# Will this change to a Trainium2 kernel pass its check?

The kernel runs 3 model parts in a row (ditl, santa, persimmon) on the 8 cores of one Trainium2 chip. It is written with Tile and Bass and kept as a source tree under src/, which a build step joins into one file. The check builds it, runs it in the instruction-level simulator with the race detector on, and compares the outputs with a reference. The source before the change passes.

## The change

~~~diff
--- a/src/santa/attend.py
+++ b/src/santa/attend.py
@@ -2,7 +2,7 @@
 from src.common.geometry import P
 from src.santa.config import ATTENTION, HEAD, HEADS
 from src.santa.project import place_keys
-def attend(env, roles, pool, scratch, g):
+def attend(env, roles, pool, scratch, g, fillers=()):
     place_keys(env, roles["work"], g)
     q, k, v = lambda: env["s_q"], lambda: env["s_k"], lambda: env["s_v"]
     shift = attention.diagonal_shift(env, roles["work"], scratch["diag"])
@@ -20,5 +20,5 @@
             out=lambda: rows[:, :, h * HEAD : (h + 1) * HEAD], shift=shift,
             mark=f"s.attn.{g.name}" if last else "", after=after if last else None,
         )
-    yield from attention.pipeline(env, ATTENTION, roles, pool, scratch["w"], [unit(h) for h in range(HEADS)], [])
+    yield from attention.pipeline(env, ATTENTION, roles, pool, scratch["w"], [unit(h) for h in range(HEADS)], fillers)
 
--- a/src/schedule.py
+++ b/src/schedule.py
@@ -1,3 +1,4 @@
+from itertools import chain
 from concourse import mybir
 from src.common import consts
 from src.common.arena import Banks, Slots
@@ -183,17 +184,18 @@
         if name == "b":
             loom.until("d.down.c")
             d_mlp.finish(env, work, pool, self.d["c"])
-        loom.later(f"s.q.{name}", project.queries(env, self.roles["wide"], s))
+        else:
+            loom.later("s.q.a", project.queries(env, self.roles["wide"], s))
     def santa_attention(self, name):
-        env, loom = self.env, self.env.loom
+        env, loom, roles = self.env, self.env.loom, self.roles
         if name == "a":
             env.nc.scalar.preload_act_table_set(EXP_AND_LN)
             s_load.weight(env, "w_up")
+            flips = chain.from_iterable(p_attend.flip_keys(env, roles["work"], c) for c in range(4, SEQS // CHUNK))
+            fillers = {"a": [(("third", 1), project.queries(env, roles["chain"], self.s["b"]))], "b": [(("third", 1), flips)]}
             for g in S_GROUPS:
-                loom.later(f"s.attention.{g.name}", s_attend.attend(env, self.roles, self.pool, self.scratch["s"], g))
-            for c in range(4, SEQS // CHUNK):
-                loom.later("p.keys", p_attend.flip_keys(env, self.roles["work"], c))
-            loom.later("s.fold.up", fold.up_bias(env, self.roles["work"], self.s_columns))
+                loom.later(f"s.attention.{g.name}", s_attend.attend(env, roles, self.pool, self.scratch["s"], g, fillers[g.name]))
+            loom.later("s.fold.up", fold.up_bias(env, roles["work"], self.s_columns))
         loom.until(f"s.attn.{name}")
         env.fill(6)
     def santa_output(self, name):
~~~

## Review

The diff moves the query projection of group b and the key flips from loom.later calls in src/schedule.py into fillers passed to attention.pipeline. This read of lines 30 to 109 of src/schedule.py, above the hunk at line 183, asks how roles, loom names and the stages of group a and b are set up in that file.

~~~text
$ cat -n src/schedule.py | sed -n '30,109p'
30	from src.santa import mlp as s_mlp
31	from src.santa import out as s_out
32	from src.santa.config import COLUMNS as S_COLUMNS
33	from src.santa.config import DOWN_ORDER
34	from src.santa.config import GROUPS as S_GROUPS
35	from src.santa.plan import regions as s_regions
36	from src.traffic import GROUPS as EXCHANGES
37	EXP_AND_LN = "natural_log_exp_and_others"
38	ORDERED = {mybir.EngineType.PE, mybir.EngineType.Activation, mybir.EngineType.DVE, mybir.EngineType.Pool, mybir.EngineType.SP}
39	STAGES = (
40	    "start", "d.mod", "d.attn.a", "d.out.a", "d.attn.b", "d.out.b", "d.attn.c", "d.out.c", "d.down.a", "d.fin.a", "d.down.b",
41	    "d.fin.b", "s.attn.a", "s.out.a", "s.attn.b", "s.out.b", "s.up.a", "s.up.b", "s.down.5", "p.qkv", "p.attn", "p.out", "s.down.2", "end",
42	)
43	def regions():
44	    return consts.regions() + d_regions() + s_regions() + p_regions()
45	class Run:
46	    def __init__(self, env, stack):
47	        self.env, arena = env, env.arena
48	        self.pool = stack.enter_context(env.tc.tile_pool(name="small", bufs=1))
49	        self.roles = {
50	            "s1": Banks(arena, (0, 2), "s1"), "work": Banks(arena, (4, 5), "work"), "pv": Banks(arena, (6,), "pv"),
51	            "wide": Banks(arena, (0, 1, 2, 3), "wide"), "chain": Banks(arena, (7,), "chain"),
52	            "late": Banks(arena, (4, 5, 6, 7), "late"), "values": Banks(arena, (7, 4, 5), "values"),
53	        }
54	        self.roles["s2"] = self.roles["work"]
55	        self.scratch = {
56	            tag: {
57	                "w": Slots(arena, (f"{tag}_w0", f"{tag}_w1")), "diag": Slots(arena, (f"{tag}_diag0", f"{tag}_diag1")),
58	                "mrow": Slots(arena, (f"{tag}_mrow0", f"{tag}_mrow1")),
59	            }
60	            for tag in "ds"
61	        }
62	        self.d_columns, self.s_columns, self.p_columns = (
63	            Columns(table, f"{tag}_rows", f"{tag}_cols") for table, tag in ((D_COLUMNS, "d"), (S_COLUMNS, "s"), (P_COLUMNS, "p"))
64	        )
65	        self.line = Line(env, "line")
66	        self.d = {g.name: g for g in D_GROUPS}
67	        self.s = {g.name: g for g in S_GROUPS}
68	        self.unfinished, self.writes = list(DOWN_ORDER), [((3, 4, 5), 3, 3), ((0, 1), 0, 2), ((2,), 2, 1)]
69	    def steps(self):
70	        env, loom, roles = self.env, self.env.loom, self.roles
71	        yield "start", self.load_first
72	        yield "start", self.first_norm
73	        yield "d.mod", self.modulate
74	        for name in "abc":
75	            yield f"d.attn.{name}", lambda: self.ditl_attention(name)
76	            yield f"d.out.{name}", lambda: self.ditl_output(name)
77	        yield "d.down.a", self.plan_ditl_mlp
78	        for name in "ab":
79	            yield f"d.down.{name}", lambda: (loom.until(f"d.down.{name}"), env.fill(8))
80	            yield f"d.fin.{name}", lambda: self.between_layers(name)
81	        for name in "ab":
82	            yield f"s.attn.{name}", lambda: self.santa_attention(name)
83	            yield f"s.out.{name}", lambda: self.santa_output(name)
84	        yield "s.up.a", lambda: self.santa_up("a")
85	        yield "s.up.b", self.load_after_up
86	        yield "s.up.b", lambda: self.santa_up("b")
87	        yield "s.down.5", self.santa_first_down
88	        yield "p.qkv", self.persimmon_rows
89	        yield "p.attn", self.persimmon_attention
90	        yield "p.out", lambda: loom.until(f"s.down.{DOWN_ORDER[-1]}")
91	        yield "s.down.2", self.santa_last_down
92	    def load_first(self):
93	        env, work = self.env, self.roles["work"]
94	        env.stream, env.traffic = Stream(env), Traffic(env, EXCHANGES)
95	        env.take("d_h1")
96	        for g in D_GROUPS:
97	            d_load.rows(env, g)
98	        consts.load(env)
99	        d_load.condition(env)
100	        d_load.modulation(env)
101	        d_load.mod_bias(env)
102	        d_load.input_weights(env)
103	        self.d_columns.load(env)
104	        d_first.pick(env)
105	    def first_norm(self):
106	        env, work, wide, pool = self.env, self.roles["work"], self.roles["wide"], self.pool
107	        a, b, _ = D_GROUPS
108	        modulation.condition(env, work, pool)
109	        env.nc.scalar.preload_act_table_set(EXP_AND_LN)
~~~

Those lines showed the roles: work is banks 4 and 5, pv bank 6, chain bank 7, s1 banks 0 and 2, values 7, 4, 5. This read follows the second hunk down the file and asks what stands before and after the queries and flips, and what the old order was.

~~~text
$ cat -n src/schedule.py | sed -n '128,207p'
128	        d_attend.begin(env)
129	        for g, m in ((a, 1), (b, 1), (a, 0), (c, 1)):
130	            if g is c:
131	                d_first.flip(env, wide, c)
132	                d_first.own_columns(env, wide)
133	            for _ in d_attend.queries_or_keys(env, work, g, m):
134	                pass
135	        modulation.add_gated_bias(env, pool, env["d_xf"][:], P, 2, columns.of(env, "ditl_b_o"))
136	        consts.load_masks(env)
137	        for cols in (self.s_columns, self.p_columns):
138	            cols.load(env)
139	        env.loom.later("d.attn", d_attend.attend(env, self.roles, pool, self.scratch["d"]))
140	        env.fill(4)
141	        up_bias = columns.of(env, "ditl_b_up")
142	        modulation.bias_through(env, work, bias[:, 3:7], lambda k, m: w_up[:, k, m * P : (m + 1) * P], 4, 3, up_bias)
143	    def ditl_attention(self, name):
144	        env, loom = self.env, self.env.loom
145	        if name == "a":
146	            s_load.weight(env, "w_o")
147	        loom.until(f"d.attn.{name}")
148	        if name == "c":
149	            loom.later("d.up.a", d_mlp.up(env, self.roles["wide"], self.line, self.d["a"]))
150	        env.fill(6)
151	    def ditl_output(self, name):
152	        env, work, g = self.env, self.roles["chain"], self.d[name]
153	        d_out.project_out(env, work, self.pool, g)
154	        d_out.spread(env, work, self.pool, self.d_columns, g)
155	    def plan_ditl_mlp(self):
156	        env, loom, wide, work, s_cols = self.env, self.env.loom, self.roles["wide"], self.roles["work"], self.s_columns
157	        for cols in (s_cols, self.p_columns):
158	            cols.flip(env, work)
159	        fold.vectors(env)
160	        p_load.keys(env)
161	        self.folded = fold.input_weights(env, work, self.pool, s_cols)
162	        loom.later("d.down.a", braid(d_mlp.down(env, wide, self.line, self.d["a"]), self.folded, 2))
163	        loom.later("d.up.b", d_mlp.up(env, wide, self.line, self.d["b"]))
164	        loom.later("d.down.b", d_mlp.down(env, wide, self.line, self.d["b"]))
165	        for name in "c":
166	            loom.later(f"d.up.{name}", d_mlp.up(env, wide, self.line, self.d[name]))
167	            loom.later(f"d.down.{name}", d_mlp.down(env, wide, self.line, self.d[name]))
168	        for c in range(4):
169	            loom.later("p.keys", p_attend.flip_keys(env, work, c))
170	    def between_layers(self, name):
171	        env, loom, work, pool, s = self.env, self.env.loom, self.roles["chain"], self.pool, self.s[name]
172	        if name == "a":
173	            for tile in ("s_k", "s_v", "s_q", "s_xf"):
174	                env.take(tile)
175	            env.nc.gpsimd.memset(env["s_v"][:, :, 128:129], 1.0)
176	        d_mlp.finish(env, work, pool, self.d[name])
177	        env.fill(0.5)
178	        project.spread(env, work, pool, s)
179	        project.residual(env, self.s_columns, s)
180	        if name == "a":
181	            project.bias_diagonals(env)
182	        project.keys_and_values(env, work, s)
183	        if name == "b":
184	            loom.until("d.down.c")
185	            d_mlp.finish(env, work, pool, self.d["c"])
186	        loom.later(f"s.q.{name}", project.queries(env, self.roles["wide"], s))
187	    def santa_attention(self, name):
188	        env, loom = self.env, self.env.loom
189	        if name == "a":
190	            env.nc.scalar.preload_act_table_set(EXP_AND_LN)
191	            s_load.weight(env, "w_up")
192	            for g in S_GROUPS:
193	                loom.later(f"s.attention.{g.name}", s_attend.attend(env, self.roles, self.pool, self.scratch["s"], g))
194	            for c in range(4, SEQS // CHUNK):
195	                loom.later("p.keys", p_attend.flip_keys(env, self.roles["work"], c))
196	            loom.later("s.fold.up", fold.up_bias(env, self.roles["work"], self.s_columns))
197	        loom.until(f"s.attn.{name}")
198	        env.fill(6)
199	    def santa_output(self, name):
200	        env, work, g = self.env, self.roles["chain"], self.s[name]
201	        s_out.project_out(env, work, g)
202	        if name == "b":
203	            env.loom.later("s.up.a", s_mlp.up(env, self.roles["wide"], self.line, self.s["a"]))
204	        s_out.spread(env, work, self.pool, self.s_columns, g)
205	    def santa_up(self, name):
206	        env, loom, late = self.env, self.env.loom, self.roles["late"]
207	        if name == "a":
~~~

The same role lines give s1, s2, pv and chain as separate bank lists, and the diff hands chain to project.queries. This read of src/santa/project.py, which the diff calls, asks which tiles queries reads and writes.

~~~text
$ cat -n src/santa/project.py | sed -n '1,60p'
1	from src.common import exchange
2	from src.common.env import ACT, ALU, BF16
3	from src.common.geometry import P, in_token_order, token_order
4	from src.common.linear import accumulate, features_by_tokens
5	from src.common.norm import column_norm
6	from src.santa.config import EPS, HALF, HEAD, HEADS
7	def spread(env, banks, pool, g):
8	    y, own = env[f"d_y_{g.name}"], env.take(f"s_n1_{g.name}")
9	    column_norm(env, banks, pool, own[:], y[:], y, HALF, g.own, EPS, False)
10	    exchange.gather_columns(env, f"s_h1_{g.name}", own[:])
11	def residual(env, columns, g):
12	    nc, n, x, y = env.nc, g.own, env["s_xf"], env[f"d_y_{g.name}"]
13	    for half in range(2):
14	        ks = slice(half * HALF, (half + 1) * HALF)
15	        bias = columns.of(env, "santa_b_o")[:, ks].unsqueeze(2).to_broadcast([P, HALF, n])
16	        nc.gpsimd.tensor_add(x[:, ks, g.mine], y[:], bias)
17	def keys_and_values(env, banks, g):
18	    nc, n, own, w = env.nc, len(g.tiles), env[f"s_n1_{g.name}"], env["s_w_one"]
19	    kv_own = env.take(f"s_kv_own_{g.name}")
20	    ps = banks.next([g.own, 2, P])
21	    pairs = [(own[:, k, :], w[:, k, 2:4, :].rearrange("p m c -> p (m c)")) for k in range(HALF)]
22	    flat = env["s_kv_bias"][:].rearrange("p m c -> p (m c)")
23	    accumulate(env, ps[:].rearrange("t m c -> t (m c)"), [*pairs, (env["ones"][:, : g.own], flat)])
24	    env.fill(0.2)
25	    nc.vector.tensor_copy(kv_own[:], ps[:])
26	    exchange.gather(env, f"s_kv_in_{g.name}", kv_own[:], "R (j i) m e -> S (R i) j m e", j=n)
27	def place_keys(env, banks, g):
28	    n, kv_in = len(g.tiles), env[f"s_kv_in_{g.name}"]
29	    ps = banks.next([P, n, P], BF16)
30	    for t in range(n):
31	        env.nc.tensor.transpose(ps[:, t, :], kv_in[:, t, 0, :], env["ident"][:])
32	    env.nc.vector.tensor_copy(env["s_k"][:, g.first : g.first + g.cols], ps[:].rearrange("p t c -> p (t c)"))
33	    env.nc.scalar.copy(env["s_v"][:, g.tiles[0] : g.tiles[0] + n, :HEAD], kv_in[:, :, 1, :])
34	def bias_diagonals(env):
35	    diag = env.take("s_kv_bias")
36	    for m in range(2):
37	        env.nc.vector.tensor_scalar(diag[:, m, :], env["ident"][:], env["s_bias"][:, 2 + m : 3 + m], None, ALU.mult)
38	def queries(env, banks, g):
39	    nc, n = env.nc, len(g.tiles)
40	    weight = lambda k, m: env["s_w_one"][:, k, m, :]
41	    def evacuate(m, ps):
42	        out = env["s_q"][:, m, g.first : g.first + g.cols]
43	        nc.scalar.activation(token_order(out, n), in_token_order(ps[:], n), ACT.Identity, bias=env["s_bias"][:, m : m + 1])
44	    yield from features_by_tokens(env, banks, weight, HALF, range(HEADS), lambda k: env[f"s_h1_{g.name}"][:, :, k, :], g.cols, evacuate)
~~~

The diff passes fillers to attention.pipeline with the key ("third", 1). This search over src asks where pipeline and its fillers are defined and which other callers use them, so that the moment at which a filler advances can be read.

~~~text
$ grep -rnE 'fillers|pipeline\(|"third"|flip_keys|p\.keys|s\.q\.' src
src/ditl/attend.py:54:    fillers = [(("third", 0), values(env, roles["values"]))]
src/ditl/attend.py:55:    fillers += [(("first", 2 + 2 * i), queries_or_keys(env, roles["chain"], g, 0)) for i, g in enumerate(GROUPS[1:])]
src/ditl/attend.py:56:    return attention.pipeline(env, ATTENTION, roles, pool, scratch["w"], units, fillers)
src/schedule.py:169:            loom.later("p.keys", p_attend.flip_keys(env, work, c))
src/schedule.py:186:        loom.later(f"s.q.{name}", project.queries(env, self.roles["wide"], s))
src/schedule.py:195:                loom.later("p.keys", p_attend.flip_keys(env, self.roles["work"], c))
src/common/pace.py:17:        self.at = dict.fromkeys(("first", "second", "third", "shift"), (0, 0))
src/common/pace.py:27:            "third": lambda: self.weighted.get(u),
src/common/attention.py:72:def pipeline(env, cfg, roles, pool, slots, units, fillers):
src/common/attention.py:81:        "third": lambda u: blend(env, cfg, roles["pv"], pool, u.w, u), "second": lambda u: weights(env, cfg, roles["s2"], u.w, u),
src/common/attention.py:83:    streams, fillers = {}, list(fillers)
src/common/attention.py:84:    while pace.at["third"][0] < n:
src/common/attention.py:88:        due = any(deadline == (stage, u) for deadline, _ in fillers) and i == 0
src/common/attention.py:89:        if fillers and (due or start > pace.pe + 0.15):
src/common/attention.py:90:            piece = next(fillers[0][1], None)
src/common/attention.py:92:                fillers.pop(0)
src/common/attention.py:104:            if stage == "third":
src/santa/attend.py:23:    yield from attention.pipeline(env, ATTENTION, roles, pool, scratch["w"], [unit(h) for h in range(HEADS)], [])
src/persimmon/attend.py:7:def flip_keys(env, banks, c):
~~~

The search put the filler logic in src/common/attention.py from line 72, with a due test at line 88 and a loop that ends when stage third reaches n. This read asks whether a filler deadline is enforced.

~~~text
$ cat -n src/common/attention.py | sed -n '16,95p'
16	@dataclass
17	class Unit:
18	    tiles: tuple
19	    q1: object
20	    k1: object
21	    q2: object
22	    k2: object
23	    v: object
24	    out: object
25	    shift: object
26	    row: object = None
27	    mark: str = ""
28	    after: object = None
29	    top_type: object = F32
30	def maxima(env, cfg, banks, pool, u):
31	    nc = env.nc
32	    top = pool.tile([P, len(u.tiles)], u.top_type, name="top", bufs=3)
33	    for t, j in enumerate(u.tiles):
34	        seen = cfg.seen(j)
35	        ps = banks.next([P, seen])
36	        for lo in range(0, seen, 512):
37	            hi = min(seen, lo + 512)
38	            masked = cfg.causal and hi == seen
39	            nc.tensor.matmul(ps[:, lo:hi], lhsT=u.q1(t), rhs=u.k1(lo, hi), start=True, stop=not masked)
40	            if masked:
41	                nc.tensor.matmul(ps[:, seen - P : seen], lhsT=env["ident"][:], rhs=env["mask_qk"][:], start=False, stop=True)
42	        nc.vector.tensor_reduce(top[:, t : t + 1], ps[:], axis=mybir.AxisListType.X, op=ALU.max, negate=True)
43	        yield cost(1, seen + P * cfg.causal)
44	    u.top = top
45	def weights(env, cfg, banks, out, u):
46	    nc, n = env.nc, len(u.tiles)
47	    last = u.tiles[-1] + 1 if cfg.causal else cfg.keys // P
48	    for kt in range(last):
49	        skip = sum(1 for j in u.tiles if cfg.causal and j < kt)
50	        lo, cols = skip * P, (n - skip) * P
51	        ps = banks.next([P, cols])
52	        on_diagonal = cfg.causal and kt in u.tiles
53	        nc.tensor.matmul(ps[:], lhsT=u.k2(kt), rhs=u.q2(lo, lo + cols), start=True, stop=u.add is None)
54	        if u.add is not None:
55	            u.add(ps, lo, cols, not on_diagonal)
56	        if on_diagonal:
57	            nc.tensor.matmul(ps[:, :P], lhsT=env["ident"][:], rhs=env["mask_kq"][:], start=False, stop=True)
58	        nc.scalar.activation(out[:, kt, lo : lo + cols], ps[:], ACT.Exp, scale=cfg.scale)
59	        yield cost(1 if u.add is None else 2, cols) + cost(on_diagonal, P)
60	def blend(env, cfg, banks, pool, w, u):
61	    nc = env.nc
62	    ps = banks.next([P, len(u.tiles), cfg.width + 1])
63	    for t, j in enumerate(u.tiles):
64	        last = cfg.seen(j) // P - 1
65	        for kt in range(last + 1):
66	            nc.tensor.matmul(ps[:, t, :], lhsT=w[:, kt, t * P : (t + 1) * P], rhs=u.v(kt), start=kt == 0, stop=kt == last)
67	        yield cost(last + 1, cfg.width + 1)
68	    n = len(u.tiles)
69	    share = pool.tile([P, n], F32, name="share")
70	    nc.vector.reciprocal(share[:], ps[:, :, cfg.width])
71	    nc.vector.tensor_mul(u.out(), ps[:, :, : cfg.width], share[:].unsqueeze(2).to_broadcast([P, n, cfg.width]))
72	def pipeline(env, cfg, roles, pool, slots, units, fillers):
73	    n = len(units)
74	    pace = Pace(
75	        rows={i: [cfg.seen(j) for j in u.tiles] for i, u in enumerate(units)},
76	        second={i: [P * sum(not cfg.causal or j >= kt for j in u.tiles) for kt in range(cfg.seen(u.tiles[-1]) // P)] for i, u in enumerate(units)},
77	        n=n,
78	    )
79	    stages = {
80	        "first": lambda u: maxima(env, cfg, roles["s1"], pool, u), "shift": lambda u: _shift(env, slots, u),
81	        "third": lambda u: blend(env, cfg, roles["pv"], pool, u.w, u), "second": lambda u: weights(env, cfg, roles["s2"], u.w, u),
82	    }
83	    streams, fillers = {}, list(fillers)
84	    while pace.at["third"][0] < n:
85	        starts = {s: pace.ready(s) for s in stages}
86	        start, stage = min((at, k, s) for k, (s, at) in enumerate(starts.items()) if at is not None)[::2]
87	        u, i = pace.at[stage]
88	        due = any(deadline == (stage, u) for deadline, _ in fillers) and i == 0
89	        if fillers and (due or start > pace.pe + 0.15):
90	            piece = next(fillers[0][1], None)
91	            if piece is None:
92	                fillers.pop(0)
93	            else:
94	                pace.pe += piece
95	                yield piece
~~~

The diff's first hunk starts in src/santa/attend.py, where HEADS units are built and the last one carries the mark. This read asks how a unit of a group reads s_q.

~~~text
$ cat -n src/santa/attend.py | sed -n '1,24p'
1	from src.common import attention
2	from src.common.geometry import P
3	from src.santa.config import ATTENTION, HEAD, HEADS
4	from src.santa.project import place_keys
5	def attend(env, roles, pool, scratch, g):
6	    place_keys(env, roles["work"], g)
7	    q, k, v = lambda: env["s_q"], lambda: env["s_k"], lambda: env["s_v"]
8	    shift = attention.diagonal_shift(env, roles["work"], scratch["diag"])
9	    rows = scratch["mrow"].next()
10	    def after():
11	        n = len(g.tiles)
12	        attention.send_rows(env, rows[:, :n, :], f"s_mixed_{g.name}", n)
13	        yield 0.0
14	    def unit(h):
15	        last = h == HEADS - 1
16	        return attention.Unit(
17	            tiles=g.tiles, q1=lambda t: q()[:, h, g.first + t * P : g.first + (t + 1) * P], k1=lambda lo, hi: k()[:, lo:hi],
18	            q2=lambda lo, hi: q()[:, h, g.first + lo : g.first + hi], k2=lambda kt: k()[:, kt * P : (kt + 1) * P],
19	            v=lambda kt: v()[:, kt, : HEAD + 1],
20	            out=lambda: rows[:, :, h * HEAD : (h + 1) * HEAD], shift=shift,
21	            mark=f"s.attn.{g.name}" if last else "", after=after if last else None,
22	        )
23	    yield from attention.pipeline(env, ATTENTION, roles, pool, scratch["w"], [unit(h) for h in range(HEADS)], [])
~~~

The search put flip_keys at src/persimmon/attend.py line 7, called with the work banks. This read asks which tiles it writes, whether it takes or drops any tile, and how many yields it holds open with a bank.

~~~text
$ cat -n src/persimmon/attend.py | sed -n '1,50p'
1	from concourse import mybir
2	from src.common.env import ACT, ALU, BF16, F32
3	from src.common.geometry import P
4	from src.common.linear import cost
5	from src.persimmon.config import BLOCKS, CHUNK, FRAME, SCALE, SEQS
6	X = mybir.AxisListType.X
7	def flip_keys(env, banks, c):
8	    nc, rows, half = env.nc, env[f"p_keys{c}"], CHUNK // 2
9	    cols = env.take(f"p_keys{c}")
10	    halves = [banks.next([P, half, BLOCKS, P], BF16) for _ in range(2)]
11	    for b in range(CHUNK):
12	        for block in range(BLOCKS):
13	            nc.tensor.transpose(halves[b // half][:, b % half, block, :], rows[:, b, block, :], env["ident"][:])
14	    nc.vector.tensor_copy(cols[:, :half, :, :], halves[0][:])
15	    nc.scalar.copy(cols[:, half:, :, :], halves[1][:])
16	    yield cost(CHUNK * BLOCKS, P)
17	def pairs_of_q(env, banks):
18	    nc, out, v_cols = env.nc, env["p_q_pairs"], env.take("p_v_cols")
19	    for block in range(BLOCKS):
20	        at = slice(block * P, (block + 1) * P)
21	        ps = banks.next([P, 2, SEQS], BF16)
22	        nc.tensor.transpose(ps[:, 0, :], env["p_qk"][:, 0, at], env["ident"][:SEQS, :SEQS])
23	        nc.tensor.transpose(ps[:, 1, :], env["p_v_rows"][:, at], env["ident"][:SEQS, :SEQS])
24	        for h in range(2):
25	            rows = slice(64 * h, 64 * h + 64)
26	            nc.vector.tensor_copy(out[rows, block, h, :SEQS], ps[rows, 0, :])
27	        nc.vector.tensor_copy(v_cols[:, block, :], ps[:, 1, :])
28	def scores(env, banks, pool):
29	    nc, q, out = env.nc, env["p_q_pairs"], env["p_s_cols"]
30	    ps = banks.next([P, BLOCKS, 2, FRAME])
31	    for b in range(SEQS):
32	        for block in range(BLOCKS):
33	            keys = env[f"p_keys{b // CHUNK}"][:, b % CHUNK, block, :]
34	            nc.tensor.matmul(ps[:, block, :, b], lhsT=keys, rhs=q[:, block, :, b], start=True, stop=True)
35	    env.fill(0.4)
36	    nc.vector.tensor_copy(out[:, :, :, :SEQS], ps[:, :, :, :SEQS])
37	    prod = pool.tile([SEQS, 4, 64], F32, name="p_prod")
38	    qkv = env["p_qk"]
39	    nc.vector.tensor_mul(prod[:].rearrange("f h e -> f (h e)"), qkv[:, 0, :], qkv[:, 1, :])
40	    rows = pool.tile([SEQS, 4], F32, name="p_new_rows")
41	    nc.vector.tensor_reduce(rows[:], prod[:], axis=X, op=ALU.add)
42	    new = env["p_s_new"]
43	    for h in range(2):
44	        nc.vector.tensor_copy(new[64 * h : 64 * h + SEQS, :], rows[:].rearrange("f (c h) -> f h c", h=2)[:, h, :])
45	def softmax(env, banks, pool):
46	    nc, new = env.nc, env["p_s_new"]
47	    w_rows, w_cols = env.take("p_w_rows"), env.take("p_w_cols")
48	    ps = banks.next([P, BLOCKS, P])
49	    for block in range(BLOCKS):
50	        nc.tensor.transpose(ps[:, block, :], env["p_s_cols"][:, block, :, :].rearrange("s h f -> s (h f)"), env["ident_f32"][:])
~~~

flip_keys at line 9 takes a new p_keys tile inside its body and fills both work banks before one yield; lines 88 to 95 of attention.py advance the fillers before the first piece of a deadline's stage and unit; the read stopped at line 95. This search asks where p_keys, s_h1, s_w_one, s_mrow and s_w0 are placed, and until which stage.

~~~text
$ grep -rnE 'p_keys|s_h1_|s_w_one|_mrow|_w0|s_kv_in|"s_q"|s_bias' src
src/ditl/plan.py:62:    ("d_mrow0", (P, 3, 128), BF16, "start", "d.out.c", 163872),
src/ditl/plan.py:63:    ("d_mrow1", (P, 3, 128), BF16, "start", "d.out.c", 164640),
src/ditl/plan.py:67:    ("d_w0", (P, 8, 384), BF16, "start", "d.out.b", 124928),
src/traffic.py:4:    ("d_h_c", "d_parts_a", "d_parts_b", "s_h1_a", "s_kv_in_a"),
src/traffic.py:5:    ("d_parts_c", "s_h1_b", "s_kv_in_b"),
src/schedule.py:57:                "w": Slots(arena, (f"{tag}_w0", f"{tag}_w1")), "diag": Slots(arena, (f"{tag}_diag0", f"{tag}_diag1")),
src/schedule.py:58:                "mrow": Slots(arena, (f"{tag}_mrow0", f"{tag}_mrow1")),
src/schedule.py:169:            loom.later("p.keys", p_attend.flip_keys(env, work, c))
src/schedule.py:173:            for tile in ("s_k", "s_v", "s_q", "s_xf"):
src/schedule.py:195:                loom.later("p.keys", p_attend.flip_keys(env, self.roles["work"], c))
src/santa/project.py:10:    exchange.gather_columns(env, f"s_h1_{g.name}", own[:])
src/santa/project.py:18:    nc, n, own, w = env.nc, len(g.tiles), env[f"s_n1_{g.name}"], env["s_w_one"]
src/santa/project.py:26:    exchange.gather(env, f"s_kv_in_{g.name}", kv_own[:], "R (j i) m e -> S (R i) j m e", j=n)
src/santa/project.py:28:    n, kv_in = len(g.tiles), env[f"s_kv_in_{g.name}"]
src/santa/project.py:37:        env.nc.vector.tensor_scalar(diag[:, m, :], env["ident"][:], env["s_bias"][:, 2 + m : 3 + m], None, ALU.mult)
src/santa/project.py:40:    weight = lambda k, m: env["s_w_one"][:, k, m, :]
src/santa/project.py:42:        out = env["s_q"][:, m, g.first : g.first + g.cols]
src/santa/project.py:43:        nc.scalar.activation(token_order(out, n), in_token_order(ps[:], n), ACT.Identity, bias=env["s_bias"][:, m : m + 1])
src/santa/project.py:44:    yield from features_by_tokens(env, banks, weight, HALF, range(HEADS), lambda k: env[f"s_h1_{g.name}"][:, :, k, :], g.cols, evacuate)
src/santa/plan.py:9:    ("s_w_one", (P, 8, 4, 128), BF16, "d.down.a", "s.attn.a", 122880),
src/santa/plan.py:10:    ("s_bias", (P, 4), F32, "d.down.a", "s.attn.a", 196832),
src/santa/plan.py:17:    ("s_q", (P, 2, 768), BF16, "d.fin.a", "s.out.a", 38912),
src/santa/plan.py:21:    ("s_kv_in_a", (P, 3, 2, 128), BF16, "d.out.b", "s.attn.a", 161792),
src/santa/plan.py:23:    ("s_h1_a", (P, 8, 8, 48), BF16, "d.out.b", "s.attn.a", 155648),
src/santa/plan.py:31:    ("s_kv_in_b", (P, 3, 2, 128), BF16, "d.fin.a", "s.attn.a", 169472),
src/santa/plan.py:33:    ("s_h1_b", (P, 8, 8, 48), BF16, "d.fin.a", "s.attn.a", 110592),
src/santa/plan.py:43:    ("s_mrow0", (P, 3, 256), BF16, "d.fin.b", "s.up.a", 186880),
src/santa/plan.py:44:    ("s_mrow1", (P, 3, 256), BF16, "d.fin.b", "s.up.a", 188416),
src/santa/plan.py:57:    ("s_w0", (P, 6, 384), BF16, "d.fin.b", "s.attn.b", 180736),
src/santa/fold.py:18:    env.take("s_w_one")
src/santa/fold.py:20:    yield from _through(env, banks, env.take("s_bias")[:], lambda k, m: env["s_w_in"][:, k, m, :], 4, columns, "santa_b_a", env["s_cols"][:, first : first + 4])
src/santa/fold.py:22:        w, one = env["s_w_in"], env["s_w_one"]
src/santa/attend.py:7:    q, k, v = lambda: env["s_q"], lambda: env["s_k"], lambda: env["s_v"]
src/persimmon/plan.py:7:    ("p_keys0", (P, 6, 2, 128), BF16, "d.down.a", "p.attn", 171520),
src/persimmon/plan.py:8:    ("p_keys1", (P, 6, 2, 128), BF16, "d.down.a", "p.attn", 119808),
src/persimmon/plan.py:9:    ("p_keys2", (P, 6, 2, 128), BF16, "d.down.a", "p.attn", 143360),
src/persimmon/plan.py:10:    ("p_keys3", (P, 6, 2, 128), BF16, "d.down.a", "p.attn", 41984),
src/persimmon/plan.py:11:    ("p_keys4", (P, 6, 2, 128), BF16, "d.down.a", "p.attn", 152576),
src/persimmon/plan.py:12:    ("p_keys5", (P, 6, 2, 128), BF16, "d.down.a", "p.attn", 174592),
src/persimmon/plan.py:13:    ("p_keys6", (P, 6, 2, 128), BF16, "d.down.a", "p.attn", 177664),
(46 lines in all)
~~~

s_w_one, s_bias and s_h1_b end at s.attn.a in src/santa/plan.py lines 9, 10 and 33; p_keys4 to p_keys6 keep one address from d.down.a to p.attn. Open hazards: a later tile over those three, w_up above all; pipeline's tail; loom order of the flips. This read asks what starts at s.attn.a and at which address.

~~~text
$ cat -n src/santa/plan.py | sed -n '1,80p'
1	from src.common.arena import Region
2	from src.common.env import BF16, F32
3	from src.common.geometry import P
4	TABLE = (
5	    ("s_rows", (P, 128), BF16, "d.mod", "d.down.a", 169504),
6	    ("s_cols", (P, 108), F32, "d.down.a", "s.out.b", 197888),
7	    ("s_vec_bf", (P, 108), BF16, "d.down.a", "s.attn.b", 199520),
8	    ("s_w_in", (P, 16, 4, 128), BF16, "d.mod", "d.down.a", 24576),
9	    ("s_w_one", (P, 8, 4, 128), BF16, "d.down.a", "s.attn.a", 122880),
10	    ("s_bias", (P, 4), F32, "d.down.a", "s.attn.a", 196832),
11	    ("s_up_bias", (P, 8), F32, "s.out.a", "s.up.b", 194848),
12	    ("s_w_o", (P, 16, 2048), BF16, "d.attn.a", "s.out.b", 45056),
13	    ("s_w_up", (P, 16, 1024), BF16, "s.attn.a", "s.up.b", 0),
14	    ("s_w_down", (P, 8, 2048), BF16, "s.up.b", "p.out", 45056),
15	    ("s_k", (P, 768), BF16, "d.fin.a", "s.out.a", 185344),
16	    ("s_v", (P, 6, 130), BF16, "d.fin.a", "s.out.a", 192512),
17	    ("s_q", (P, 2, 768), BF16, "d.fin.a", "s.out.a", 38912),
18	    ("s_xf", (P, 16, 96), F32, "d.fin.a", "s.down.2", 32768),
19	    ("s_y", (P, 16, 96), BF16, "s.down.5", "s.down.2", 38912),
20	    ("s_kv_own_a", (48, 2, 128), BF16, "d.fin.a", "d.fin.b", 30720),
21	    ("s_kv_in_a", (P, 3, 2, 128), BF16, "d.out.b", "s.attn.a", 161792),
22	    ("s_n1_a", (P, 8, 48), BF16, "d.fin.a", "d.down.b", 31232),
23	    ("s_h1_a", (P, 8, 8, 48), BF16, "d.out.b", "s.attn.a", 155648),
24	    ("s_mixed_a", (48, 8, 256), BF16, "d.fin.b", "s.out.a", 139264),
25	    ("s_xr_a", (P, 16, 48), BF16, "s.out.a", "s.out.a", 112128),
26	    ("s_ht_a", (P, 16, 48), BF16, "s.out.a", "s.attn.b", 110592),
27	    ("s_h_a", (P, 8, 16, 48), BF16, "s.out.a", "s.up.a", 122880),
28	    ("s_hid_a", (P, 8, 384), BF16, "s.out.b", "p.out", 146432),
29	    ("s_yrows0", (48, 2048), BF16, "p.attn", "s.down.2", 28672),
30	    ("s_kv_own_b", (48, 2, 128), BF16, "d.fin.b", "s.out.a", 199744),
31	    ("s_kv_in_b", (P, 3, 2, 128), BF16, "d.fin.a", "s.attn.a", 169472),
32	    ("s_n1_b", (P, 8, 48), BF16, "d.fin.b", "s.out.a", 198592),
33	    ("s_h1_b", (P, 8, 8, 48), BF16, "d.fin.a", "s.attn.a", 110592),
34	    ("s_mixed_b", (48, 8, 256), BF16, "d.fin.b", "s.out.b", 135168),
35	    ("s_xr_b", (P, 16, 48), BF16, "s.out.b", "s.out.b", 40448),
36	    ("s_ht_b", (P, 16, 48), BF16, "s.out.b", "s.up.b", 38912),
37	    ("s_h_b", (P, 8, 16, 48), BF16, "s.out.a", "s.up.b", 155648),
38	    ("s_hid_b", (P, 8, 384), BF16, "s.up.a", "p.qkv", 180736),
39	    ("s_yrows2", (16, 2048), BF16, "s.down.2", "end", 0),
40	    ("s_yrows1", (48, 2048), BF16, "s.down.2", "end", 4096),
41	    ("s_part_0", (P, 8, 16, 16), BF16, "s.down.5", "p.out", 139264),
42	    ("s_part_1", (P, 8, 16, 16), BF16, "s.down.5", "s.down.2", 110592),
43	    ("s_mrow0", (P, 3, 256), BF16, "d.fin.b", "s.up.a", 186880),
44	    ("s_mrow1", (P, 3, 256), BF16, "d.fin.b", "s.up.a", 188416),
45	    ("s_kv_bias", (P, 2, 128), BF16, "d.fin.a", "d.fin.b", 32000),
46	    ("s_mt", (P, 16, 48), BF16, "s.out.a", "s.out.b", 195584),
47	    ("s_parts_0", (P, 8, 16, 16), BF16, "s.up.b", "p.attn", 186880),
48	    ("s_parts_1", (P, 8, 16, 16), BF16, "p.qkv", "s.down.2", 135168),
49	    ("s_parts_2", (P, 8, 16, 16), BF16, "p.attn", "s.down.2", 81920),
50	    ("s_parts_3", (P, 8, 16, 16), BF16, "s.up.b", "p.qkv", 102400),
51	    ("s_parts_4", (P, 8, 16, 16), BF16, "s.up.b", "p.qkv", 106496),
52	    ("s_parts_5", (P, 8, 16, 16), BF16, "s.up.b", "s.down.5", 135168),
53	    ("s_every_3", (P, 3, 2048), BF16, "p.qkv", "p.attn", 155648),
54	    ("s_every_0", (P, 2, 2048), BF16, "p.attn", "s.down.2", 86016),
55	    ("s_every_2", (P, 1, 2048), BF16, "p.attn", "s.down.2", 24576),
56	    ("s_folding", (P, 512), F32, "d.down.a", "d.down.a", 183808),
57	    ("s_w0", (P, 6, 384), BF16, "d.fin.b", "s.attn.b", 180736),
58	    ("s_w1", (P, 6, 384), BF16, "d.fin.b", "s.attn.b", 146432),
59	    ("s_diag0", (P, 3, 128), BF16, "d.fin.b", "s.attn.b", 151040),
60	    ("s_diag1", (P, 3, 128), BF16, "d.fin.b", "s.attn.b", 151808),
61	)
62	def regions():
63	    return [Region(*row) for row in TABLE]
~~~

s_w_up starts at s.attn.a at address 0 and, with 32768 bytes, ends below s_h1_b at 110592; s_k, s_v and s_q end at s.out.a, before s.attn.b. The flips can push attention b later. This read asks whether src/common/arena.py, named in the schedule imports, enforces the stage bounds, and how Banks hands out a bank.

~~~text
$ cat -n src/common/arena.py | sed -n '1,80p'
1	from dataclasses import dataclass
2	from concourse import bass, mybir
3	SBUF_BYTES = 198 * 1024
4	BANK_BYTES = 2048
5	BANKS = 8
6	ALIGN = 32
7	@dataclass(frozen=True)
8	class Region:
9	    name: str
10	    shape: tuple
11	    dtype: object
12	    first: str
13	    last: str
14	    at: int
15	    @property
16	    def bytes(self):
17	        n = mybir.dt.size(self.dtype)
18	        for extent in self.shape[1:]:
19	            n *= extent
20	        return -(-n // ALIGN) * ALIGN
21	def check_plan(regions, stages):
22	    when, placed = {s: i for i, s in enumerate(stages)}, []
23	    for r in regions:
24	        lo, hi, end = when[r.first], when[r.last], r.at + r.bytes
25	        assert lo <= hi and end <= SBUF_BYTES, r
26	        for other, a, b, x, y in placed:
27	            assert other != r.name and not (a < end and r.at < b and x <= hi and lo <= y), f"{r.name} meets {other}"
28	        placed.append((r.name, r.at, end, lo, hi))
29	class Arena:
30	    def __init__(self, tc, stack, regions, stages):
31	        self.regions = {r.name: r for r in regions}
32	        check_plan(regions, stages)
33	        self.when, self.now = {s: i for i, s in enumerate(stages)}, 0
34	        self.strays = set()
35	        self.sbuf = stack.enter_context(tc.tile_pool(name="arena", bufs=1))
36	        self.psum = stack.enter_context(tc.tile_pool(name="banks", bufs=1, space=bass.MemoryType.PSUM))
37	    def enter(self, stage):
38	        assert self.when[stage] >= self.now, f"{stage} comes too late"
39	        self.now = self.when[stage]
40	    def check(self, name):
41	        r = self.regions[name]
42	        if not self.when[r.first] <= self.now <= self.when[r.last]:
43	            stage = next(s for s, i in self.when.items() if i == self.now)
44	            self.strays.add(f"{name} lives {r.first}..{r.last}, used in {stage}")
45	    def take(self, name):
46	        self.check(name)
47	        r = self.regions[name]
48	        return self.sbuf.tile(list(r.shape), r.dtype, name=name, offset=r.at)
49	    def bank(self, first, shape, dtype, name):
50	        return self.psum.tile(shape, dtype, name=name, offset=first * BANK_BYTES)
51	class Banks:
52	    def __init__(self, arena, firsts, name):
53	        self.arena, self.firsts, self.name, self.turn = arena, firsts, name, 0
54	    def next(self, shape, dtype=mybir.dt.float32):
55	        first = self.firsts[self.turn % len(self.firsts)]
56	        self.turn += 1
57	        return self.arena.bank(first, shape, dtype, self.name)
58	class Slots:
59	    def __init__(self, arena, names):
60	        self.arena, self.names, self.turn = arena, names, 0
61	    def next(self, shape=None, dtype=None):
62	        r = self.arena.regions[self.names[self.turn % len(self.names)]]
63	        self.arena.check(r.name)
64	        self.turn += 1
65	        return self.arena.sbuf.tile(list(shape or r.shape), dtype or r.dtype, name=r.name, offset=r.at)
~~~

Arena.check only records a stray name when a tile is used outside its stages, and Banks.next rotates, so the one-bank list chain returns bank 7 every time. Open: whether queries keeps two banks at once, and who acts on strays. This search asks for the code around features_by_tokens, the strays reader, and the loom's until, later and fill.

~~~text
$ grep -rnE 'features_by_tokens|evacuate\(|strays|def (fill|until|later|advance|step)|s_up_bias|for m in (ms|outs|range\(len)|\[banks\.next|def up_bias' src
src/ditl/mlp.py:13:        def evacuate():
src/ditl/mlp.py:22:        def evacuate():
src/ditl/attend.py:4:from src.common.linear import accumulate, cost, features_by_tokens
src/ditl/attend.py:21:    def evacuate(_, ps):
src/ditl/attend.py:26:    return features_by_tokens(env, banks, lambda k, m: env["d_w_qkv"][:, k, m, :], K, (m,), lambda k: env["d_h1"][:, k, cols], g.cols, evacuate)
src/schedule.py:69:    def steps(self):
src/schedule.py:282:    assert not env.arena.strays, "\n".join(sorted(env.arena.strays))
src/common/line.py:22:                    evacuate().then_inc(emptied, 1)
src/common/arena.py:34:        self.strays = set()
src/common/arena.py:44:            self.strays.add(f"{name} lives {r.first}..{r.last}, used in {stage}")
src/common/loom.py:6:    def later(self, scope, work):
src/common/loom.py:20:    def fill(self, us):
src/common/loom.py:25:    def until(self, mark):
src/common/env.py:21:    def fill(self, us):
src/common/linear.py:20:def features_by_tokens(env, banks, weight, k_tiles, m_tiles, act, cols, evacuate):
src/common/linear.py:24:        evacuate(m, ps)
src/santa/mlp.py:13:        ps, bias = banks.next([P, g.cols]), env["s_up_bias"]
src/santa/mlp.py:14:        def evacuate():
src/santa/mlp.py:25:        def evacuate():
src/santa/project.py:4:from src.common.linear import accumulate, features_by_tokens
src/santa/project.py:41:    def evacuate(m, ps):
src/santa/project.py:44:    yield from features_by_tokens(env, banks, weight, HALF, range(HEADS), lambda k: env[f"s_h1_{g.name}"][:, :, k, :], g.cols, evacuate)
src/santa/plan.py:11:    ("s_up_bias", (P, 8), F32, "s.out.a", "s.up.b", 194848),
src/santa/fold.py:28:def up_bias(env, banks, columns):
src/santa/fold.py:30:    yield from _through(env, banks, env.take("s_up_bias")[:], tile, M, columns, "santa_b_m", columns.of(env, "santa_b_up"))
src/persimmon/attend.py:10:    halves = [banks.next([P, half, BLOCKS, P], BF16) for _ in range(2)]
~~~

linear.py shows evacuate(m, ps) at line 24, four lines below its def; that queries holds one bank is likely, the lines between were not printed. schedule.py line 282 asserts that no stray exists. Which fill stands around attention b, with four flips added? This search asks for fills, cost and lookup checks.

~~~text
$ grep -rnE 'env\.fill\(|arena\.check|def cost|return .*(max\(|cols \*|cols\) ?[*/])|\bus\b|def __getitem__|^SEQS|CHUNK =|, CHUNK' src
src/ditl/mlp.py:31:    env.fill(0.5)
src/ditl/mlp.py:37:    env.fill(0.5)
src/ditl/out.py:11:    env.fill(0.4)
src/ditl/out.py:13:    env.fill(1.2)
src/schedule.py:79:            yield f"d.down.{name}", lambda: (loom.until(f"d.down.{name}"), env.fill(8))
src/schedule.py:140:        env.fill(4)
src/schedule.py:150:        env.fill(6)
src/schedule.py:177:        env.fill(0.5)
src/schedule.py:198:        env.fill(6)
src/schedule.py:209:            env.fill(1)
src/schedule.py:212:                env.fill(10)
src/schedule.py:219:        env.fill(1)
src/schedule.py:224:        env.fill(11)
src/schedule.py:234:        env.fill(8.5)
src/schedule.py:237:        env.fill(7.5)
src/schedule.py:251:        env.fill(1)
src/schedule.py:256:        env.fill(5)
src/schedule.py:262:        env.fill(1)
src/schedule.py:264:        env.fill(1)
src/common/pace.py:29:        return None if needs is None else max(self.pe, needs)
src/common/pace.py:30:    def take(self, stage, us, start):
src/common/pace.py:32:        self.pe = start + us
src/common/norm.py:27:    env.fill(0.3)
src/common/norm.py:33:    env.fill(0.12 * k_tiles)
src/common/norm.py:35:    env.fill(0.3)
src/common/warm.py:4:    def warm(us):
src/common/warm.py:6:        for _ in range(max(1, int(us / EACH))):
src/common/arena.py:63:        self.arena.check(r.name)
src/common/loom.py:20:    def fill(self, us):
src/common/loom.py:21:        while us > 0 and self.backlog:
src/common/loom.py:22:            us -= self._piece()
src/common/loom.py:23:        if us > WARM_FROM:
src/common/loom.py:24:            self.warm(us - WARM_FROM / 2)
src/common/env.py:21:    def fill(self, us):
src/common/env.py:22:        self.loom.fill(us)
src/common/env.py:26:    def __getitem__(self, name):
src/common/env.py:27:        self.arena.check(name)
src/common/linear.py:5:def cost(matmuls, columns):
src/common/linear.py:6:    return matmuls * max(LEAST, columns * COLUMN + 0.002)
src/common/attention.py:120:        env.fill(0.2)
(62 lines in all)
~~~

Arena.check runs on each env lookup (env.py lines 26 to 27), and schedule.py line 198 gives 6 us of fill after each s.attn mark. Fills in the santa output code and the value of COLUMN were not printed, so the stage bound of s_q, s_k and s_v stays open. Does the changed kernel pass the check?

## Verdict

1. The change moves queries of group b from the wide banks before attention a to chain bank 7 inside it, and the key flips from after attention b into it.
2. Unfinished queries: attention.py lines 84 to 95 advance the filler before the first piece of stage third of unit 1. The last unit carries the mark. Closed for the deadline; lines 96 to 111 were not read.
3. Bytes: s_w_one, s_bias and s_h1_b live through s.attn.a (santa/plan.py lines 9, 10, 33), and s_w_up ends below 110592. Closed.
4. Banks: s1 has 0 and 2, work 4 and 5, pv 6, chain 7 (schedule.py lines 50 to 51). weights and flip_keys hold no work bank across a yield (attention.py lines 48 to 59, attend.py lines 10 to 16). That queries holds one chain bank at a time is likely; linear.py lines 21 to 23 were not read.
5. p_keys4 to p_keys6 keep their place from d.down.a to p.attn. Closed for those.
6. The greatest risk is open: s_q, s_k and s_v end at s.out.a, lookups are checked, and line 282 asserts no strays. Flips delay the last blend of b. s_up_bias, taken after both the flips and attention b, may start at s.out.a, which suggests that the fills likely reach beyond both. A pass is likely.

Forecast: passes.

## The check

~~~text
tile_stack_ditl_santa_persimmon.py: 41 modules, 1825 lines
Relative error of output 0 in the simulator: 2.259e-03
Relative error of output 1 in the simulator: 4.502e-03
Relative error of output 2 in the simulator: 5.109e-03
1 passed
~~~

## What the pass rests on

The run printed 1 passed with three relative errors below 6e-03, so the changed kernel passes. The bank of the queries was left open because linear.py lines 21 to 23 were not printed. Does features_by_tokens yield while its PSUM tile is half accumulated, and does it take one bank for each m?

~~~text
$ cat -n src/common/linear.py | sed -n '1,40p'
1	from src.common.geometry import P
2	COLUMN = 1 / 1950
3	LEAST = 0.026
4	GRAIN = 0.5
5	def cost(matmuls, columns):
6	    return matmuls * max(LEAST, columns * COLUMN + 0.002)
7	def accumulate(env, ps, pairs):
8	    for _ in accumulating(env, ps, len(pairs), lambda i: pairs[i], 0):
9	        pass
10	def accumulating(env, ps, n, pair, columns):
11	    traced = 0.0
12	    for i in range(n):
13	        lhsT, rhs = pair(i)
14	        env.nc.tensor.matmul(ps, lhsT=lhsT, rhs=rhs, start=i == 0, stop=i == n - 1)
15	        traced += cost(1, columns)
16	        if traced >= GRAIN and i < n - 1:
17	            yield traced
18	            traced = 0.0
19	    yield traced
20	def features_by_tokens(env, banks, weight, k_tiles, m_tiles, act, cols, evacuate):
21	    for m in m_tiles:
22	        ps = banks.next([P, cols])
23	        yield from accumulating(env, ps[:], k_tiles, lambda k: (weight(k, m), act(k)), cols)
24	        evacuate(m, ps)
25	def few_tokens(env, banks, weight, k_tiles, m_tiles, act, n):
26	    ps = banks.next([P, m_tiles, n])
27	    for m in range(m_tiles):
28	        accumulate(env, ps[:, m, :], [(weight(k, m), act(k)) for k in range(k_tiles)])
29	    return ps
30	def add_blocks(env, banks, recv, n):
31	    ps = banks.next([P, n])
32	    accumulate(env, ps[:], [(env["ident"][:], recv[:, r, :]) for r in range(recv.shape[1])])
33	    return ps
~~~

linear.py lines 14 to 18 yield between matmuls of one accumulation once 0.5 us is traced, and line 22 takes one bank for each m, so a queries bank can stay half filled across yields. Which stage pieces does Pace let in between, by the ready times in pace.py?

~~~text
$ cat -n src/common/pace.py | sed -n '1,50p'
1	from dataclasses import dataclass, field
2	HOP = 0.06
3	def dve_max(columns):
4	    return 0.16 + columns / 960
5	def act_exp(columns):
6	    return 0.17 + columns / 1200
7	@dataclass
8	class Pace:
9	    rows: dict
10	    second: dict
11	    n: int
12	    pe: float = 0.0
13	    dve: float = 0.0
14	    act: float = 0.0
15	    slots: dict = field(default_factory=lambda: {"first": [0.0, 0.0], "second": [0.0, 0.0]})
16	    def __post_init__(self):
17	        self.at = dict.fromkeys(("first", "second", "third", "shift"), (0, 0))
18	        self.maxima, self.shifted, self.weighted, self.blended = {}, {}, {}, {-2: 0.0, -1: 0.0}
19	    def ready(self, stage):
20	        u, i = self.at[stage]
21	        if u >= self.n:
22	            return None
23	        needs = {
24	            "first": lambda: self.slots["first"][0],
25	            "shift": lambda: self.maxima.get(u),
26	            "second": lambda: None if u not in self.shifted or u - 2 not in self.blended else max(self.shifted[u], self.slots["second"][0]),
27	            "third": lambda: self.weighted.get(u),
28	        }[stage]()
29	        return None if needs is None else max(self.pe, needs)
30	    def take(self, stage, us, start):
31	        u, i = self.at[stage]
32	        self.pe = start + us
33	        if stage == "first":
34	            self.dve = max(self.dve, self.pe + HOP) + dve_max(self.rows[u][i])
35	            self.slots["first"] = self.slots["first"][1:] + [self.dve]
36	            last = i + 1 == len(self.rows[u])
37	            if last:
38	                self.maxima[u] = self.dve + HOP
39	        elif stage == "shift":
40	            self.act = max(self.act, self.pe + HOP) + 0.47
41	            self.shifted[u], last = self.act + HOP, True
42	        elif stage == "second":
43	            self.act = max(self.act, self.pe + HOP) + act_exp(self.second[u][i])
44	            self.slots["second"] = self.slots["second"][1:] + [self.act]
45	            last = i + 1 == len(self.second[u])
46	            if last:
47	                self.weighted[u] = self.act + HOP
48	        else:
49	            last = i + 1 == len(self.rows[u])
50	            if last:
~~~

The same linear.py lines leave the order after a filler piece to the pipeline loop, whose lines 96 to 111 were not printed before. What does the loop do after a filler yields?

~~~text
$ cat -n src/common/attention.py | sed -n '84,140p'
84	    while pace.at["third"][0] < n:
85	        starts = {s: pace.ready(s) for s in stages}
86	        start, stage = min((at, k, s) for k, (s, at) in enumerate(starts.items()) if at is not None)[::2]
87	        u, i = pace.at[stage]
88	        due = any(deadline == (stage, u) for deadline, _ in fillers) and i == 0
89	        if fillers and (due or start > pace.pe + 0.15):
90	            piece = next(fillers[0][1], None)
91	            if piece is None:
92	                fillers.pop(0)
93	            else:
94	                pace.pe += piece
95	                yield piece
96	            continue
97	        if i == 0:
98	            streams[stage] = stages[stage](units[u])
99	        piece = next(streams[stage])
100	        yield piece
101	        if pace.take(stage, piece, start):
102	            for extra in streams[stage]:
103	                yield extra
104	            if stage == "third":
105	                yield from units[u].after() if units[u].after else ()
106	                if units[u].mark:
107	                    yield units[u].mark
108	def _shift(env, slots, u):
109	    u.w = slots.next()
110	    u.add = u.shift(env, u)
111	    yield 0.3
112	def send_rows(env, rows, name, n):
113	    exchange.scatter(env, name, rows, "R (S i) t f -> S (t i) R f", t=n)
114	def turn_rows(env, banks, out, mixed, n):
115	    blocks = mixed.shape[1]
116	    for b in range(0, blocks, 8):
117	        ps = banks.next([P, 8, n], BF16)
118	        for i in range(8):
119	            env.nc.tensor.transpose(ps[:, i, :], mixed[:, b + i, :], env["ident"][:n, :n])
120	        env.fill(0.2)
121	        copy = env.nc.scalar.copy if b else env.nc.vector.tensor_copy
122	        copy(out[:, b : b + 8, :], ps[:])
123	def diagonal_shift(env, banks, slots):
124	    def shift(env, u):
125	        nc, diag = env.nc, slots.next()
126	        for t in range(len(u.tiles)):
127	            nc.vector.tensor_scalar(diag[:, t, :], env["ident"][:], u.top[:, t : t + 1], None, ALU.mult)
128	        def add(ps, lo, cols, stop):
129	            rhs = diag[:, lo // P : (lo + cols) // P, :].rearrange("p t q -> p (t q)")
130	            nc.tensor.matmul(ps[:], lhsT=env["ones"][:], rhs=rhs, start=False, stop=stop)
131	        return add
132	    return shift
133	def row_shift(env, banks):
134	    def shift(env, u):
135	        nc, n = env.nc, len(u.tiles)
136	        ps = banks.next([1, n * P])
137	        for t in range(n):
138	            nc.tensor.matmul(ps[:, t * P : (t + 1) * P], lhsT=u.top[:, t : t + 1], rhs=env["ident"][:], start=True, stop=True)
139	        nc.scalar.copy(u.row(), ps[:])
140	        return None
~~~

pace.py and attention.py lines 84 to 107 show that after one filler piece a stage may take its own PSUM bank, while queries still holds its bank until evacuate. Chain bank 7 keeps them apart. If queries takes the two work banks, which stage second also rotates through as its list s2, does the kernel still build?

The safety rests on the bank list of the queries filler. accumulating yields after three matmuls of 384 columns, so the tile of queries stays open while pipeline starts other pieces. Chain is bank 7, which s1, work and pv do not hold. With work, two tiles of weights rotate onto banks 4 and 5 before evacuate is issued. A matmul of weights on PE would then wait for the Activation read in evacuate, which likely stands behind the Exp that needs this very matmul. The scheduler should find that cycle at the build and stop with a tile slot that is never released.

~~~diff
--- a/src/schedule.py
+++ b/src/schedule.py
@@ -192,7 +192,7 @@
             env.nc.scalar.preload_act_table_set(EXP_AND_LN)
             s_load.weight(env, "w_up")
             flips = chain.from_iterable(p_attend.flip_keys(env, roles["work"], c) for c in range(4, SEQS // CHUNK))
-            fillers = {"a": [(("third", 1), project.queries(env, roles["chain"], self.s["b"]))], "b": [(("third", 1), flips)]}
+            fillers = {"a": [(("third", 1), project.queries(env, roles["work"], self.s["b"]))], "b": [(("third", 1), flips)]}
             for g in S_GROUPS:
                 loom.later(f"s.attention.{g.name}", s_attend.attend(env, roles, self.pool, self.scratch["s"], g, fillers[g.name]))
             loom.later("s.fold.up", fold.up_bias(env, roles["work"], self.s_columns))
~~~

Deadlock at the build is likely: Tile's scheduler should stop on a work tile slot in bank 4 or 5, with the queries tile not released and a matmul of weights waiting for it. No simulator run should be reached.

~~~text
tile_stack_ditl_santa_persimmon.py: 41 modules, 1825 lines
E   concourse.bass_interp.DeadlockException: Deadlock detected!
E   Tile work_2808 (needed by I-2809, InstMatmult from src/common/attention.py:53) is waiting for a slot of tag 'offset=10240 bytes=2048 bufs=1 align_bytes=32' of pool 'banks' (bufs=1); all of that tag's slots are held by work_2757.
E   If the tiles on a line above must be live at the same time, raise bufs= for their tag or give some of them another tag.
E   If tiles on the same bytes must be live at the same time, give one of them other bytes, for example with offset= or a larger ring window.
Core 0 deadlocked waiting for tile slot work_2808 (space=PSUM, bytes=262144, tag=Some("offset=10240 bytes=2048 bufs=1 align_bytes=32_banks_98")) in I-2809
(cores stuck: [0]; every core's waits and its program are in check.log)
1 failed
~~~

## Why

In src/santa/project.py, queries gets its PSUM tiles through features_by_tokens, and accumulating in src/common/linear.py yields (lines 17 and 19) before evacuate reads the tile. As a filler, queries can thus leave a tile open while pipeline in src/common/attention.py starts pieces of its stages. The change gives queries chain, bank 7; weights uses work, banks 4 and 5.

With queries on work too, the build deadlocked: work_2808, needed by the matmul of weights at attention.py:53, waited for bank 5 (offset 10240), held by work_2757. That this is the tile of queries is likely; the message names no owner. The runs do not isolate the deadlines or the stage bounds.

In these runs, the kernel passed with group b's queries on chain, a bank apart from those of weights, and deadlocked with both on work.

Read before the verdict: src/schedule.py:30-109, src/schedule.py:128-207, src/santa/project.py:1-60, src/common/attention.py:16-95, src/santa/attend.py:1-24, src/persimmon/attend.py:1-50, src/santa/plan.py:1-80, src/common/arena.py:1-80.
